# Will this change to a Trainium2 kernel pass its check?

The kernel runs 3 model parts in a row (retnet, hunyuan, clip) on the 8 cores of one Trainium2 chip. It is written with Tile and Bass and kept as a source tree under src/, which a build step joins into one file. The check builds it, runs it in the instruction-level simulator with the race detector on, and compares the outputs with a reference. The source before the change passes.

## The change

~~~diff
--- a/src/hunyuan/ffn.py
+++ b/src/hunyuan/ffn.py
@@ -5,6 +5,7 @@
 from src.common.norm import centred, feature_sum, rsqrt_ln
 from src.common.order import scoped
 from src.hunyuan.config import D, HALF, HT, KT, NT, OWN, RUN, SL
+FIRST_PIECE = 3
 HALVES = 2
 @scoped
 def centre(L):
@@ -76,12 +77,14 @@
     dst = L.hid[:, ht, 3 * hf:3 * hf + 3, :].rearrange("p i (r j) -> p r i j", r=8)
     nc.scalar.activation(dst, u[:].rearrange("p r (i j) -> p r i j", j=16), ACT.Gelu_apprx_tanh, bias=L.bup[:, ht:ht + 1])
 @scoped
-def up_first(L, meanwhile):
+def up_first(L, between, meanwhile):
     ups = [L.bank("up", [128, 8, HALF]) for _ in range(HT)]
     for kt in range(KT):
         for ht in range(HT):
             product(L.nc, ups[ht][:], [up_pair(L, 0, ht, kt)], opens=kt == 0, closes=kt == KT - 1)
-    meanwhile()
+        if kt == FIRST_PIECE - 1:
+            between(L)
+    meanwhile(L)
     for ht in range(HT):
         up_finish(L, ups[ht], 0, ht)
 @scoped
--- a/src/hunyuan/layer.py
+++ b/src/hunyuan/layer.py
@@ -10,7 +10,7 @@
     text_bias, text_copy, text_norm, text_scale, text_share, text_turn, turn_mix2,
 )
 from src.hunyuan.ffn import (
-    COLUMNS, HALVES, alloc_ffn, centre, deviation, down_columns, down_finish, down_matmul, gate_rows, hand_rows, own_gate,
+    COLUMNS, FIRST_PIECE, HALVES, alloc_ffn, centre, deviation, down_columns, down_finish, down_matmul, gate_rows, hand_rows, own_gate,
     move_gate, parts_sent, prepare_up, residual_rows, send_part, split_gate, up_first, up_second,
 )
 from src.hunyuan.loads import load_attention, load_cross, load_down, load_ffn
@@ -87,7 +87,7 @@
     load_ffn(L)
 def second_norm(L, open_next):
     centre(L)
-    for i, (k0, k1) in enumerate(((0, 3), (3, KT))):
+    for i, (k0, k1) in enumerate(((0, FIRST_PIECE), (FIRST_PIECE, KT))):
         L.block.broadcast(L.cAll[0][:, :, k0:k1, :], L.cT[:, 0, k0:k1, :], f"c{i}", repeat="R p m t -> S p R m t")
     deviation(L)
     L.block.broadcast(L.rall[:], L.rstd[:], "rall", repeat="R p t -> S p R t")
@@ -99,12 +99,13 @@
     alloc_ffn(L)
     L.warm_pe(6, 4)
     prepare_up(L)
+    up_first(L, gate, residual_rows)
+def gate(L):
     finish_mod(L, 5)
     split_gate(L)
     for g in (0, 4, 8):
         gate_rows(L, g)
     own_gate(L)
-    up_first(L, lambda: residual_rows(L))
 def open_last(L, landing, slots):
     L.recv = [L.tile("recv", [128, 8, SL], BF) for _ in range(NT)]
     L.block = L.exchange.open([*L.recv, *landing], numbered(part=NT, sent=HALVES) + slots, reads=NT, stream="last")
--- a/src/hunyuan/plan.py
+++ b/src/hunyuan/plan.py
@@ -8,7 +8,7 @@
 """
 ORDER_OUTPUT = "km0 km1 gain share f2 base w73 mix0 w71 mix1 o0 o1 o2 load"
 ORDER_CROSS = """
-cq0 bco cq1 cn0 mod3 cq2 cn1 cs0 cq3 cn2 cs1 cT0 cs2 w22 cv0 cn3 cT1 f3 cs3 w32 cv1 cT2 w22 mT0 cv2 cT3
-co0 cv3 mT1 co1 mT2 mod5 co2
+cq0 bco cq1 cn0 mod3 cq2 cn1 cs0 cq3 cn2 cs1 cT0 cs2 w22 cv0 cn3 cT1 cs3 w32 cv1 cT2 w22 mT0 cv2 cT3
+co0 cv3 mT1 co1 mT2 f3 w41 co2 mod5
 """
 
~~~

## Review

The diff moves finish_mod(L, 5), split_gate, gate_rows and own_gate from before up_first into the middle of its matmul loop, after all HT banks named up are taken. This look reads ffn.py around the hunk: which banks and tiles do up_first, gate_rows, split_gate and own_gate allocate?

~~~text
$ cat -n src/hunyuan/ffn.py | sed -n '1,80p'
1	import concourse.bass as bass
2	from src.common.handover import rows_to_dies
3	from src.common.matmul import accumulate, add_up, product, split, turn
4	from src.common.names import ACT, ALU, AX, BF, each
5	from src.common.norm import centred, feature_sum, rsqrt_ln
6	from src.common.order import scoped
7	from src.hunyuan.config import D, HALF, HT, KT, NT, OWN, RUN, SL
8	HALVES = 2
9	@scoped
10	def centre(L):
11	    nc = L.nc
12	    mean = L.bank("mean", [128, OWN])
13	    feature_sum(nc, mean[:], L.ones[:], [L.x2b[:, m, :] for m in range(KT)])
14	    for hf in range(2):
15	        ts = slice(HALF * hf, HALF * hf + HALF)
16	        centred(nc, L.cT[:, hf, :, :], mean[:, ts], L.x2T[:, :, ts], D)
17	@scoped
18	def deviation(L):
19	    nc = L.nc
20	    nc.vector.tensor_tensor(L.csq[:], L.cT[:], L.cT[:], ALU.mult)
21	    var = L.bank("var", [128, OWN])
22	    feature_sum(nc, var[:], L.ones[:], [L.csq[:, :, m, :] for m in range(KT)])
23	    rsqrt_ln(nc, L.rstd[:], var[:], 1.0 / D, L.eps)
24	def alloc_ffn(L):
25	    L.part = {}
26	    L.hid = L.tile("hid", [128, HT, NT, 128], BF)
27	    L.o = [area.tile("o", [128, SL], BF) for area in (L.areas["o_a"], L.areas["o_b"]) for _ in range(NT // 2)]
28	@scoped
29	def prepare_up(L):
30	    nc = L.nc
31	    s3, L.bup = L.tile("s3", [128, KT, 2], BF), L.tile("bup", [128, HT])
32	    split(nc, s3, L.modT[:, KT:2 * KT])
33	    bps = L.bank("bup", [128, HT, 2])
34	    for kt in range(KT):
35	        cols = [L.wup.row(kt)[:, 128 * ht:128 * ht + 128] for ht in range(HT)]
36	        accumulate(nc, [(bps[:, ht, :], w, s3[:, kt, :], ht == kt == 0, kt == KT - 1) for ht, w in enumerate(cols)])
37	        nc.vector.tensor_scalar(L.wup.row(kt), L.wup.row(kt), L.modT[:, 2 * KT + kt:2 * KT + kt + 1], None, ALU.mult)
38	    nc.vector.tensor_reduce(L.bup[:], bps[:], AX.X, ALU.add)
39	    nc.vector.tensor_tensor(L.bup[:], L.bup[:], L.vecT[:, L.vcol["b_up"]:L.vcol["b_up"] + HT], ALU.add)
40	def split_gate(L):
41	    L.gate = L.tile("gate", [128, D])
42	    L.m5 = L.tile("m5", [128, KT, 2], BF)
43	    split(L.nc, L.m5, L.modT[:, 3 * KT:4 * KT])
44	@scoped
45	def gate_rows(L, g):
46	    nc = L.nc
47	    n = min(4, KT - g)
48	    ps = L.bank("gate", [128, 4, 128])
49	    for i in range(n):
50	        product(nc, ps[:, i, :], [(L.m5[:, g + i, j:j + 1].to_broadcast([128, 128]), L.ident[:]) for j in range(2)])
51	    nc.scalar.copy(L.gate[:, 128 * g:128 * (g + n)], ps[:, 0:n, :].rearrange("p a b -> p (a b)"))
52	@scoped
53	def own_gate(L):
54	    pid = L.program.rank(L.nc.scalar)
55	    L.gsl = L.tile("gsl", [128, SL])
56	    L.nc.scalar.copy(L.gsl[:], L.gate[:, bass.ds(pid * SL, SL)])
57	@scoped
58	def residual_rows(L):
59	    nc = L.nc
60	    gb = L.tile("gb5", [128, KT])
61	    b0 = L.vcol["b_down"]
62	    nc.vector.tensor_tensor(gb[:], L.modT[:, 3 * KT:4 * KT], L.vecT[:, b0:b0 + KT], ALU.mult)
63	    xb = L.tile("xb", [128, KT, OWN], BF)
64	    nc.vector.tensor_tensor(xb[:], L.x2T[:], each(gb[:], OWN), ALU.add)
65	    for m0, m1 in ((0, 6), (6, KT)):
66	        tp = L.bank("x2", [128, 8, 128], BF)
67	        turn(nc, tp, [xb[:, m, :] for m in range(m0, m1)], L.ident)
68	        nc.scalar.copy(L.x2rows[:, 128 * m0:128 * m1], tp[0:OWN, 0:m1 - m0, :].rearrange("p a b -> p (a b)"))
69	    L.second.broadcast(L.x2tok[:], L.x2rows[:], "x2", rearrange="R (t j) (S n) -> S (R j) t n", sizes={"j": 16, "n": SL})
70	def up_pair(L, hf, ht, kt):
71	    return L.wup.row(kt)[:, 128 * ht:128 * ht + 128], L.cAll[hf][:, :, kt, :]
72	def up_finish(L, up, hf, ht):
73	    nc = L.nc
74	    u = L.scratch("u3", [128, 8, HALF])
75	    nc.vector.tensor_tensor(u[:], up[:], L.rall[:, :, HALF * hf:HALF * hf + HALF], ALU.mult)
76	    dst = L.hid[:, ht, 3 * hf:3 * hf + 3, :].rearrange("p i (r j) -> p r i j", r=8)
77	    nc.scalar.activation(dst, u[:].rearrange("p r (i j) -> p r i j", j=16), ACT.Gelu_apprx_tanh, bias=L.bup[:, ht:ht + 1])
78	@scoped
79	def up_first(L, meanwhile):
80	    ups = [L.bank("up", [128, 8, HALF]) for _ in range(HT)]
~~~

Lines 44 to 51 show that gate_rows takes one bank "gate", and line 80 shows HT banks "up" held during the loop; split_gate allocates tiles gate and m5, own_gate gsl. Hazards: PSUM bank pressure, tile placement order, mod5 order. What does layer.py allocate and order around its hunk?

~~~text
$ cat -n src/hunyuan/layer.py | sed -n '60,139p'
60	    nc.gpsimd.memset(L.vc[:, :, :, E:E + 1], 1.0)
61	    nc.gpsimd.memset(L.kc[64:128, :, :], 0.0)
62	    L.xpT = L.tile("xpT", [128, KT, OWN])
63	    L.x1T = L.tile("x1T", [128, KT, OWN])
64	    L.x1b = L.tile("x1b", [128, KT, OWN], BF)
65	    L.mixT = L.tile("mixT", [128, KT, OWN], BF)
66	    alloc_mix(L)
67	    load_attention(L)
68	    with nc.named_scope("self_attention"):
69	        run_words(L, ORDER_ATTENTION, STEPS)
70	def output(L):
71	    L.nc.scalar.preload_act_table_set("natural_log_exp_and_others")
72	    run_words(L, ORDER_OUTPUT, STEPS)
73	def open_second(L):
74	    L.rstd = L.tile("rstd", [128, OWN])
75	    L.qc = L.tile("qc", [E, H, OWN], BF)
76	    L.cT = L.tile("cT", [128, 2, KT, HALF], BF)
77	    L.x2rows = L.tile("x2rows", [OWN, D], BF)
78	    L.rall = L.tile("rall", [128, 8, OWN])
79	    L.x2tok = L.tile("x2tok", [128, NT, SL], BF)
80	    L.cAll = [L.tile("cAll", [128, 8, KT, HALF], BF) for _ in range(2)]
81	    L.block = L.exchange.open([*L.cAll, L.rall, L.x2tok], numbered(c=3) + ["rall", "x2"])
82	def cross(L):
83	    open_second(L)
84	    L.x2T = L.xpT
85	    alloc_cross(L)
86	    run_words(L, ORDER_CROSS, STEPS)
87	    load_ffn(L)
88	def second_norm(L, open_next):
89	    centre(L)
90	    for i, (k0, k1) in enumerate(((0, 3), (3, KT))):
91	        L.block.broadcast(L.cAll[0][:, :, k0:k1, :], L.cT[:, 0, k0:k1, :], f"c{i}", repeat="R p m t -> S p R m t")
92	    deviation(L)
93	    L.block.broadcast(L.rall[:], L.rstd[:], "rall", repeat="R p t -> S p R t")
94	    L.block.broadcast(L.cAll[1][:], L.cT[:, 1, :, :], "c2", repeat="R p m t -> S p R m t")
95	    load_down(L)
96	    L.second = L.block
97	    open_next()
98	    L.nc.scalar.preload_act_table(ACT.Gelu_apprx_tanh)
99	    alloc_ffn(L)
100	    L.warm_pe(6, 4)
101	    prepare_up(L)
102	    finish_mod(L, 5)
103	    split_gate(L)
104	    for g in (0, 4, 8):
105	        gate_rows(L, g)
106	    own_gate(L)
107	    up_first(L, lambda: residual_rows(L))
108	def open_last(L, landing, slots):
109	    L.recv = [L.tile("recv", [128, 8, SL], BF) for _ in range(NT)]
110	    L.block = L.exchange.open([*L.recv, *landing], numbered(part=NT, sent=HALVES) + slots, reads=NT, stream="last")
111	LAST = 3
112	RANKS = {3: -2, 4: 2.5, 5: 5}
113	def down(L, tokens, meanwhile):
114	    for tt in range(NT - LAST):
115	        down_matmul(L, tt)
116	    known_at_end(L.nc, L.recv[0:NT - LAST])
117	    for ht in range(HT):
118	        if ht % 2 == 0:
119	            finish_tile(L, ht // 2, tokens)
120	        up_second(L, ht)
121	    L.nc.scalar.preload_act_table_set("exp_and_others")
122	    move_gate(L)
123	    meanwhile()
124	    parts_sent(L, 0)
125	def finish_tile(L, tt, tokens, bank=None):
126	    down_finish(L, tt, bank)
127	    hand_rows(L, tt, tokens.get(tt))
128	def last_products(L, bank):
129	    for tt in range(NT - LAST, NT):
130	        for columns in COLUMNS:
131	            n = columns[1] - columns[0]
132	            last = {"sets": ("last_product",)} if (tt, columns) == (NT - 1, COLUMNS[-1]) else {}
133	            yield Cost(("pe", mm(n, HT)), ("act", act(n)), bank="mm", rank=RANKS[tt], **last)
134	            down_columns(L, tt, columns, bank("mm", [128, 512]))
135	        yield Cost(("pool", 0.2), join=True, sets=("part", tt), lag=6.0, rank=0)
136	        send_part(L, tt)
137	def last_sums(L, tokens, arrivals, latency, bank):
138	    for tt in range(NT - LAST, NT):
139	        event = {"sets": arrivals[tt], "lag": latency} if tt in arrivals else {}
~~~

Lines 99 to 107 give the old order alloc_ffn, prepare_up, finish_mod 5, gate, up_first; prepare_up line 37 also uses modT. The plan hunk moves the word f3, adds w41 behind it and puts mod5 behind co2; co1 and mT2 keep their order. This look reads layer.py from the import line: what do the words f, w, mod and co do?

~~~text
$ cat -n src/hunyuan/layer.py | sed -n '1,59p'
1	from src.common.exchange import numbered
2	from src.common.handover import own_rows
3	from src.common.names import ACT, BF
4	from src.common.order import known_at_end, run_words
5	from src.common.planner import Cost, act, mm
6	from src.hunyuan.attn import alloc_attention, alloc_mix, exp_scores, first_max, max_row, score_max, share_mix, weigh_values
7	from src.hunyuan.config import D, E, H, HALF, HT, KT, M_TXT, NT, OWN, RUN, SL
8	from src.hunyuan.cross import (
9	    add_b_co, alloc_cross, co_part, cq_group, cq_norm, cross_scores, cross_turn, cross_values, text_gain, text_kv,
10	    text_bias, text_copy, text_norm, text_scale, text_share, text_turn, turn_mix2,
11	)
12	from src.hunyuan.ffn import (
13	    COLUMNS, HALVES, alloc_ffn, centre, deviation, down_columns, down_finish, down_matmul, gate_rows, hand_rows, own_gate,
14	    move_gate, parts_sent, prepare_up, residual_rows, send_part, split_gate, up_first, up_second,
15	)
16	from src.hunyuan.loads import load_attention, load_cross, load_down, load_ffn
17	from src.hunyuan.mod import LATE, finish_mod, part_mod2, share_late, share_mod2
18	from src.hunyuan.oproj import o_group, residual_base, turn_mix
19	from src.hunyuan.plan import ORDER_ATTENTION, ORDER_CROSS, ORDER_HEADS, ORDER_OUTPUT
20	from src.hunyuan.qkv import (
21	    alloc_qkv_phase, ln_apply, ln_stats, qk_bias, qk_norm, qk_rms, qk_turn, qkv_matmul, turn_tiles, v_bias, v_matmul,
22	)
23	from src.hunyuan.vectors import setup_constants, turn_head_vectors, turn_vectors
24	STEPS = {
25	    "t": turn_tiles, "s": ln_stats, "a": ln_apply, "q": qkv_matmul, "v": v_matmul, "z": qk_bias, "b": v_bias, "n": qk_rms,
26	    "m": qk_norm, "k": qk_turn, "h": turn_head_vectors,
27	    "own": lambda L: own_tokens(L), "part": lambda L, _: part_mod2(L), "mod": lambda L, i: share_mod2(L) if i == 2 else share_late(L, i), "e": first_max,
28	    "E": exp_scores, "V": weigh_values, "M": score_max, "R": max_row, "X": share_mix,
29	    "w": lambda L, bank, n: L.warm_pe(bank, n), "memT": text_turn, "memC": text_copy,
30	    "kv": text_kv, "kz": text_bias, "kn": text_norm, "km": text_scale, "vec": turn_vectors, "f": finish_mod, "base": residual_base, "mix": turn_mix,
31	    "gain": text_gain, "share": text_share,
32	    "o": lambda L, i: o_group(L, 4 * i),
33	    "cq": cq_group, "bco": add_b_co, "cn": cq_norm, "cs": cross_scores, "cT": cross_turn, "cv": cross_values,
34	    "load": load_cross, "sg": split_gate, "mT": turn_mix2, "co": co_part,
35	}
36	def early_exchanges(L):
37	    L.m2 = L.tile("m2", [128, 8, KT])
38	    return [L.m2], ["m2", "m2_read"]
39	def open_first(L):
40	    L.late = {i: L.tile(f"late{i}", [128, 8, n * KT]) for i, n in LATE.items()}
41	    L.Kall = L.tile("Kall", [128, 8, 2, M_TXT], BF)
42	    L.Vall = L.tile("Vall", [128, 8, 2, 2, E + 1], BF)
43	    L.mixg = [L.tile(f"mixg{hf}", [HALF, 8, SL], BF) for hf in range(2)]
44	    L.own = L.tile("own", [OWN, D], BF)
45	    landing = [*L.late.values(), L.Kall, L.Vall, *L.mixg, L.own]
46	    L.block = L.first = L.exchange.open(landing, ["m3", "m5", "own", "k", "v", "mix0", "mix1"], reads=1, stream="ffn")
47	def own_tokens(L):
48	    own_rows(L.block, L.own[:], L.x, "own", RUN)
49	    L.block.release("own")
50	def prepare(L):
51	    alloc_qkv_phase(L)
52	    setup_constants(L)
53	def heads(L, more):
54	    alloc_attention(L)
55	    run_words(L, ORDER_HEADS, STEPS | more)
56	def attention(L):
57	    nc = L.nc
58	    L.kc = L.tile("kc", [128, 2, M_TXT], BF)
59	    L.vc = L.tile("vc", [128, 2, 2, E + 1], BF)
~~~

The diff names banks by L.bank and words by finish_mod and mod5. The hazards named so far are PSUM pressure, tile order and modulation order. Where in src are bank, the modulation steps, the words and the scopes defined and used?

~~~text
$ grep -rnE 'finish_mod|def bank|def scoped|def run_words|w41|w32|modT\b.*=|"mod|mod_|\.bank =|def fetch|PSUM' src
src/retnet/config.py:44:        self.bank = Banks(self.arena, "retnet")
src/hunyuan/config.py:27:    "hrows": "early", "m01": "m01", "mod01": "m01", "m2": "m2", "own": "own", "memx": "memx", "memT": "memT", "w_ck": "w_ck", "w_cv": "w_cv",
src/hunyuan/config.py:46:        self.bank = Banks(self.arena, "hunyuan")
src/hunyuan/layer.py:17:from src.hunyuan.mod import LATE, finish_mod, part_mod2, share_late, share_mod2
src/hunyuan/layer.py:27:    "own": lambda L: own_tokens(L), "part": lambda L, _: part_mod2(L), "mod": lambda L, i: share_mod2(L) if i == 2 else share_late(L, i), "e": first_max,
src/hunyuan/layer.py:30:    "kv": text_kv, "kz": text_bias, "kn": text_norm, "km": text_scale, "vec": turn_vectors, "f": finish_mod, "base": residual_base, "mix": turn_mix,
src/hunyuan/layer.py:102:    finish_mod(L, 5)
src/hunyuan/plan.py:11:cq0 bco cq1 cn0 mod3 cq2 cn1 cs0 cq3 cn2 cs1 cT0 cs2 w22 cv0 cn3 cT1 f3 cs3 w32 cv1 cT2 w22 mT0 cv2 cT3
src/hunyuan/vectors.py:11:    L.modT = L.tile("modT", [128, 66])
src/hunyuan/mod.py:23:def mod_matmuls(L, pieces, cols, part, at_once=None):
src/hunyuan/mod.py:25:    ps = L.bank("mod", [128, len(pieces) * n, 2])
src/hunyuan/mod.py:36:def mod_matvec(L, pieces, cols, part):
src/hunyuan/mod.py:37:    for _ in mod_matmuls(L, pieces, cols, part):
src/hunyuan/mod.py:39:def mod_finish(L, every, dst, bias):
src/hunyuan/mod.py:46:    L.mod01 = L.tile("mod01", [128, 2 * KT])
src/hunyuan/mod.py:48:    return mod_matmuls(L, L.wm01, [slice(t, D, KT) for t in range(KT)], L.part01[:], at_once=2)
src/hunyuan/mod.py:53:def finish_mod01(L):
src/hunyuan/mod.py:54:    mod_finish(L, L.m01[:], L.mod01[:], L.b01[:].rearrange("p i t -> p (i t)"))
src/hunyuan/mod.py:58:    mod_matvec(L, L.wm2, COLS, L.part2[:])
src/hunyuan/mod.py:66:    mod_matvec(L, L.wm[i], COLS, part[:])
src/hunyuan/mod.py:68:def finish_mod(L, i):
src/hunyuan/mod.py:70:    mod_finish(L, L.m2[:] if i == 2 else L.late[i][:], L.modT[:, at], L.vecT[:, at])
src/hunyuan/loads.py:33:    L.wm01, plan = plan_wmod(L, "mod01_", 0, 22 * 128, L.areas["w_mod01"], pieces=2)
src/hunyuan/loads.py:62:    L.wm2, plan = plan_wmod(L, "mod2_", 22 * 128, 11 * 128, L.areas["w_mod2"])
src/hunyuan/loads.py:70:    L.wm[3], mod = plan_wmod(L, "mod3_", 33 * 128, 22 * 128, L.areas["w_mod345"], pieces=2)
src/hunyuan/loads.py:75:    L.wm[5], mod = plan_wmod(L, "mod5_", 55 * 128, 11 * 128, L.areas["w_mod345"])
src/schedule.py:13:from src.hunyuan.mod import finish_mod01, matmuls_mod01, mod01_tiles, mod2_sent, natural_log, share_mod01, silu_cond
src/schedule.py:52:    finish_mod01(h)
src/common/arena.py:18:    def bank(self, name, shape, dtype, b):
src/common/order.py:13:def run_words(layer, order, steps):
src/common/order.py:22:def scoped(fn):
src/common/memory.py:96:        "cond": "4", "mod": "6055", "heads": "7", "tp": "012", "qk": "34", "vv": "56", "tq": "7", "first_max": "013501351701",
src/clip/config.py:78:        self.bank = GivenBanks(self.arena, "clip")
src/clip/project.py:8:QUADRANTS = "other quadrants of the PSUM bank"
~~~

The words f, w and co are finish_mod, warm_pe and co_part; mod is share_mod2 for 2 and share_late otherwise. The grep pointed to memory.py line 96, a table of bank digits per name. Which digits do gate, up, bup and co have?

~~~text
$ cat -n src/common/memory.py | sed -n '66,135p'
66	    "hunyuan up": """
67	        fixed h.w_up h.gathered h.part h.w_down h.gate h.hid h.recv h.t4 h.xb h.u3 h.second2 h.x2tok h.kept_b h.vectors
68	        h.o_a c.xn_a
69	        c.tokens_a c.w_qkv c.masks c.rows c.tokens_bc c.cols c.other c.w_o_first""",
70	    "hunyuan down": """
71	        fixed h.part_c h.gsl2 h.o_a h.o_b h.part h.w_down h.part_b h.hid h.recv h.t4 h.x2tok h.kept_b h.vectors
72	        c.h0 c.hid c.x c.mix c.own c.temp c.smask c.probs c.pt c.xn_a
73	        c.tokens_a c.w_qkv c.masks c.rows c.tokens_bc c.cols c.other c.w_o_first""",
74	    "clip start": """
75	        fixed h.o_a h.o_b c.xn c.tokens_a c.h0 c.hid c.x c.hm c.mix c.own c.cols c.other c.w_o_first c.w_qkv c.masks c.rows
76	        c.tokens_bc c.yall c.ha""",
77	    "clip": """
78	        fixed h.o_a h.o_b c.late c.ln c.h0 c.hid c.x c.hm c.mix c.own c.cols c.w_up c.w_down c.other c.smask c.pt c.probs
79	        c.y c.recv c.temp c.w_qkv c.masks c.rows c.w_o c.yall c.ha""",
80	}
81	def check(stage, names):
82	    full = {"r": "retnet", "h": "hunyuan", "c": "clip"}
83	    spans = [(*AREAS[".".join(full.get(part, part) for part in name.split("."))], name) for name in names.split()]
84	    spans.sort()
85	    for (at, size, name), (start, _, other) in zip(spans, [*spans[1:], (END, 0, "the end")]):
86	        assert at % 32 == 0 and at + size <= start, (stage, name, other)
87	for item in STAGES.items():
88	    check(*item)
89	BANKS = {
90	    "retnet": {
91	        "v_ps": "076000", "g_ps": "543226", "qk_ps": "212613", "st_ps": "27175724", "mix_ps": "045341", "mixT_ps": "534660",
92	        "o_ps": "175767", "x1_ps": "532323", "u_ps": "454545", "hidT_ps": "111113", "d_ps": "0270" + 4 * "0267" + "6734",
93	        "sum_ps": "7",
94	    },
95	    "hunyuan": {
96	        "cond": "4", "mod": "6055", "heads": "7", "tp": "012", "qk": "34", "vv": "56", "tq": "7", "first_max": "013501351701",
97	        "s": "017010101017017017", "st": "24", "pv": "6", "memT": "62", "kT": "6", "vectors": "0",
98	        "own": "12", "mixT": "3", "acc": "012", "cq": "01", "css": "2", "cs": "34730147", "ctp": "5", "cpv": "6", "m2T": "2",
99	        "co": "017", "mean": "3", "gate": "56", "var": "4", "bup": "7", "up": "012345", "x2": "67", "dn": "012345",
100	    },
101	    "clip": {"t": "120", "mm": "345", "s": "67"},
102	}
~~~

Line 96 of memory.py holds bank digits per name, and the grep also pointed to arena.py line 18, def bank. How does that function map the digit to PSUM, and does taking a bank wait on or refuse one still live?

~~~text
$ cat -n src/common/arena.py | sed -n '1,60p'
1	from src.common.memory import AREAS, BANKS, END
2	from src.common.names import F32
3	BANK = 2048
4	def size_of(shape, dtype):
5	    size = 4 if dtype == F32 else 2
6	    for n in shape[1:]:
7	        size *= n
8	    return -(-size // 32) * 32
9	class Arena:
10	    def __init__(self, tc, stack):
11	        self.sbuf = stack.enter_context(tc.sbuf_pool(name="arena", bufs=1))
12	        self.psum = stack.enter_context(tc.psum_pool(name="banks", bufs=1))
13	        self.serial = 0
14	    def at(self, name, shape, dtype, offset):
15	        assert offset + size_of(shape, dtype) <= END, name
16	        self.serial += 1
17	        return self.sbuf.tile(shape, dtype, name=f"{name}_{self.serial}", offset=offset)
18	    def bank(self, name, shape, dtype, b):
19	        self.serial += 1
20	        return self.psum.tile(shape, dtype, name=f"{name}_{self.serial}", offset=BANK * b)
21	class Banks:
22	    def __init__(self, arena, layer):
23	        self.arena, self.plan = arena, BANKS[layer]
24	        self.taken = dict.fromkeys(self.plan, 0)
25	    def __call__(self, name, shape, dtype=F32):
26	        k, self.taken[name] = self.taken[name], self.taken[name] + 1
27	        return self.arena.bank(name, shape, dtype, int(self.plan[name][k % len(self.plan[name])]))
28	class GivenBanks(Banks):
29	    given = ()
30	    def __call__(self, name, shape, dtype=F32):
31	        b, *self.given = self.given
32	        assert str(b) in self.plan[name], name
33	        return self.arena.bank(name, shape, dtype, b)
34	class Ring:
35	    def __init__(self, arena, name, first, size, n, shape, dtype):
36	        self.arena, self.name, self.first, self.size, self.n = arena, name, first, size, n
37	        self.shape, self.dtype, self.turn = shape, dtype, 0
38	    def next(self, shape=None, dtype=None):
39	        shape, dtype = shape or self.shape, dtype or self.dtype
40	        assert size_of(shape, dtype) <= self.size, self.name
41	        k, self.turn = self.turn, (self.turn + 1) % self.n
42	        return self.arena.at(self.name, shape, dtype, self.first + k * self.size)
43	class Area:
44	    def __init__(self, arena, name):
45	        self.arena, self.name = arena, name
46	        self.start, self.size = AREAS[name]
47	        self.used, self.rings = 0, {}
48	    def take(self, name, size, at=None):
49	        if at is None:
50	            at, self.used = self.used, self.used + size
51	        assert at + size <= self.size, (self.name, name, at, size, self.size)
52	        return self.start + at
53	    def tile(self, name, shape, dtype, at=None):
54	        return self.arena.at(name, shape, dtype, self.take(name, size_of(shape, dtype), at))
55	    def ring(self, name, shape, dtype, n, at=None, room=None):
56	        size = room or size_of(shape, dtype)
57	        return Ring(self.arena, name, self.take(name, n * size, at), size, n, shape, dtype)
58	    def turn(self, name, shape, dtype, n=2, room=None):
59	        if name not in self.rings:
60	            self.rings[name] = self.ring(name, shape, dtype, n, room=room)
~~~

The grep pointed to mod.py lines 23 to 70 for the modulation matmuls, share_late and finish_mod. Which engine does finish_mod use, which columns of modT does it write for 3 and 5, and what does share_late send?

~~~text
$ cat -n src/hunyuan/mod.py | sed -n '1,72p'
1	from src.common.matmul import accumulate, product, split
2	from src.common.names import ACT, ALU, AX, BF
3	from src.common.order import scoped
4	from src.hunyuan.config import D, KT, SL
5	COLS = [slice(128 * j, 128 * j + 128) for j in range(KT)]
6	@scoped
7	def silu_cond(L):
8	    nc = L.nc
9	    c = L.bank("cond", [128, 2])
10	    product(nc, c[:, 0:1], [(L.cond[0:1, 0:128], L.ones[0:1, 0:1])])
11	    product(nc, c[0:48, 1:2], [(L.cond[0:1, 128:SL], L.ones[0:1, 0:1])])
12	    t = L.tile("silt", [128, 2])
13	    L.sil = L.tile("sil", [128, 2, 2], BF)
14	    nc.vector.memset(t[:], 0.0)
15	    nc.scalar.activation(t[:, 0:1], c[:, 0:1], ACT.Tanh, scale=0.5)
16	    nc.scalar.activation(t[0:48, 1:2], c[0:48, 1:2], ACT.Tanh, scale=0.5)
17	    nc.vector.tensor_scalar(t[:], t[:], 0.5, 0.5, ALU.mult, ALU.add)
18	    nc.vector.tensor_tensor(t[:, 0:1], t[:, 0:1], c[:, 0:1], ALU.mult)
19	    nc.vector.tensor_tensor(t[0:48, 1:2], t[0:48, 1:2], c[0:48, 1:2], ALU.mult)
20	    split(nc, L.sil, t[:])
21	def natural_log(L):
22	    L.nc.scalar.preload_act_table_set("natural_log_exp_and_others")
23	def mod_matmuls(L, pieces, cols, part, at_once=None):
24	    nc, n = L.nc, len(cols)
25	    ps = L.bank("mod", [128, len(pieces) * n, 2])
26	    for k, rows in ((0, 128), (1, 48)):
27	        slots = [(ps[:, i * n + j, :], w[k][:, c], L.sil[0:rows, k, :], i + j + k == 0, k == 1)
28	                 for i, w in enumerate(pieces) for j, c in enumerate(cols)]
29	        step = at_once if at_once and k == 0 else len(slots)
30	        for at in range(0, len(slots), step):
31	            accumulate(nc, slots[at:at + step])
32	            if step < len(slots):
33	                yield
34	    nc.vector.tensor_reduce(part, ps[:], AX.X, ALU.add)
35	@scoped
36	def mod_matvec(L, pieces, cols, part):
37	    for _ in mod_matmuls(L, pieces, cols, part):
38	        pass
39	def mod_finish(L, every, dst, bias):
40	    nc = L.nc
41	    nc.vector.tensor_reduce(dst, every.rearrange("p r t -> p t r"), AX.X, ALU.add)
42	    nc.vector.tensor_tensor(dst, dst, bias, ALU.add)
43	def mod01_tiles(L):
44	    L.m01 = L.tile("m01", [128, 8, 2 * KT])
45	    L.part01 = L.tile("part01", [128, 2 * KT])
46	    L.mod01 = L.tile("mod01", [128, 2 * KT])
47	def matmuls_mod01(L):
48	    return mod_matmuls(L, L.wm01, [slice(t, D, KT) for t in range(KT)], L.part01[:], at_once=2)
49	def share_mod01(L, block, matmuls):
50	    for _ in matmuls:
51	        pass
52	    block.broadcast(L.m01[:], L.part01[:], "m01", repeat="R p t -> S p R t")
53	def finish_mod01(L):
54	    mod_finish(L, L.m01[:], L.mod01[:], L.b01[:].rearrange("p i t -> p (i t)"))
55	    L.nc.vector.tensor_scalar(L.mod01[:, KT:], L.mod01[:, KT:], 1.0, None, ALU.add)
56	def part_mod2(L):
57	    L.part2 = L.tile("part2", [128, KT])
58	    mod_matvec(L, L.wm2, COLS, L.part2[:])
59	def share_mod2(L):
60	    L.rows_block.broadcast(L.m2[:], L.part2[:], "m2", read="m2_read", repeat="R p t -> S p R t")
61	def mod2_sent(L):
62	    L.rows_block.wait_reads("m2_read", 1, [L.part2])
63	LATE = {3: 2, 5: 1}
64	def share_late(L, i):
65	    part = L.tile(f"part{i}", [128, LATE[i] * KT])
66	    mod_matvec(L, L.wm[i], COLS, part[:])
67	    L.first.broadcast(L.late[i][:], part[:], f"m{i}", repeat="R p t -> S p R t")
68	def finish_mod(L, i):
69	    at = slice((i - 2) * KT, (i - 2 + LATE.get(i, 1)) * KT)
70	    mod_finish(L, L.m2[:] if i == 2 else L.late[i][:], L.modT[:, at], L.vecT[:, at])
~~~

Memory.py line 99 gives gate banks 5, 6, 5 in turn and up banks 0 to 5; arena.py line 20 places by offset with no own test. Mod.py line 70 writes modT on the vector engine. How many up banks does HT in config make live?

~~~text
$ grep -rnE '\bHT\b.*=|\bKT\b.*=|\bHALF\b.*=|\bNT\b.*=|^D\b|^D,|def warm_pe|\.modT\[|\bexecution_priority|\.release\(|\.gate\b|\.gsl\b|\.m5\b|"gate"|"gsl"|"m5"' src/hunyuan
src/hunyuan/config.py:6:KT = D // 128
src/hunyuan/config.py:7:NT = T // 128
src/hunyuan/config.py:10:HT = HID // 128
src/hunyuan/config.py:13:HALF = OWN // 2
src/hunyuan/config.py:32:    "mix2": "cross", "x2b": "cross", "csq": "cross", "gate": "gate", "hid": "hid", "xb": "xb", "recv": "recv",
src/hunyuan/config.py:47:    def warm_pe(self, bank, n):
src/hunyuan/layer.py:46:    L.block = L.first = L.exchange.open(landing, ["m3", "m5", "own", "k", "v", "mix0", "mix1"], reads=1, stream="ffn")
src/hunyuan/layer.py:49:    L.block.release("own")
src/hunyuan/layer.py:110:    L.block = L.exchange.open([*L.recv, *landing], numbered(part=NT, sent=HALVES) + slots, reads=NT, stream="last")
src/hunyuan/layer.py:133:            yield Cost(("pe", mm(n, HT)), ("act", act(n)), bank="mm", rank=RANKS[tt], **last)
src/hunyuan/plan.py:2:D t01 s2 a2 q0 Y4 s3 z0 n0 a3 q1 Y5 stores t23 z1 n1 h q2 k0 s4 part2 mod2 z2 n2 a4 q3 t4 k1 s5 z3 a5 q4 k2 n3 open z4 t5 n4
src/hunyuan/mod.py:48:    return mod_matmuls(L, L.wm01, [slice(t, D, KT) for t in range(KT)], L.part01[:], at_once=2)
src/hunyuan/mod.py:70:    mod_finish(L, L.m2[:] if i == 2 else L.late[i][:], L.modT[:, at], L.vecT[:, at])
src/hunyuan/ffn.py:32:    split(nc, s3, L.modT[:, KT:2 * KT])
src/hunyuan/ffn.py:37:        nc.vector.tensor_scalar(L.wup.row(kt), L.wup.row(kt), L.modT[:, 2 * KT + kt:2 * KT + kt + 1], None, ALU.mult)
src/hunyuan/ffn.py:41:    L.gate = L.tile("gate", [128, D])
src/hunyuan/ffn.py:42:    L.m5 = L.tile("m5", [128, KT, 2], BF)
src/hunyuan/ffn.py:43:    split(L.nc, L.m5, L.modT[:, 3 * KT:4 * KT])
src/hunyuan/ffn.py:48:    ps = L.bank("gate", [128, 4, 128])
src/hunyuan/ffn.py:50:        product(nc, ps[:, i, :], [(L.m5[:, g + i, j:j + 1].to_broadcast([128, 128]), L.ident[:]) for j in range(2)])
src/hunyuan/ffn.py:51:    nc.scalar.copy(L.gate[:, 128 * g:128 * (g + n)], ps[:, 0:n, :].rearrange("p a b -> p (a b)"))
src/hunyuan/ffn.py:55:    L.gsl = L.tile("gsl", [128, SL])
src/hunyuan/ffn.py:56:    L.nc.scalar.copy(L.gsl[:], L.gate[:, bass.ds(pid * SL, SL)])
src/hunyuan/ffn.py:62:    nc.vector.tensor_tensor(gb[:], L.modT[:, 3 * KT:4 * KT], L.vecT[:, b0:b0 + KT], ALU.mult)
src/hunyuan/ffn.py:112:    L.nc.scalar.copy(gsl[:], L.gsl[:])
src/hunyuan/ffn.py:113:    L.gsl = gsl
src/hunyuan/ffn.py:128:    nc.vector.tensor_tensor(t, total, L.gsl[:], ALU.mult)
src/hunyuan/oproj.py:9:    nc.vector.tensor_tensor(L.gb[:], L.modT[:, 0:KT], L.vecT[:, L.vcol["b_o"]:L.vcol["b_o"] + KT], ALU.mult)
src/hunyuan/oproj.py:34:    nc.vector.tensor_tensor(u[:, 0:n, :], acc[:, 0:n, :], each(L.modT[:, g:g + n], OWN), ALU.mult)
~~~

Arena.py line 20 takes PSUM tiles from a psum_pool with an explicit offset, so whether a live tile there is waited for, released or refused is decided in the library. Where does lib handle offset overlap and release of tiles?

~~~text
$ grep -rnE 'overlap|use.after.release|released|[Dd]eadlock' lib/concourse
(library or docs, not printed)
~~~

The grep of src/hunyuan placed HT = HID // 128 in config.py, not yet its value; the library grep was too wide but pointed to slot waits and a deadlock exception in tile_scheduler.py, lines 119 to 146. What do the docs say of a tile at an explicit offset and its slot's release?

~~~text
$ grep -rnE '(offset=|explicit offset|same offset|bytes).*(release|live|wait|overlap|earlier tile)|(release|deadlock).*(offset|slot|tile)' docs
(library or docs, not printed)
~~~

The gate's digits 5, 6, 5 and the up digits 0 to 5 clash only if six up banks are live in the loop. Config.py lines 10, 13 and 47, named by the grep, define HT, HALF and warm_pe: is HT six, and which bank does warm_pe write?

~~~text
$ cat -n src/hunyuan/config.py | sed -n '1,62p'
1	from src.common.arena import Banks
2	from src.common.matmul import warm
3	from src.common.names import EVERY, F32
4	from src.common.program import Stages
5	T, D, H, E = 768, 1408, 16, 88
6	KT = D // 128
7	NT = T // 128
8	M_TXT, D_TXT = 256, 1024
9	HID = 6144 // 8
10	HT = HID // 128
11	SL = D // 8
12	OWN = T // 8
13	HALF = OWN // 2
14	RUN = 16
15	SCALE = 0.106600358
16	EPS = 1e-6
17	def input_shard_spec():
18	    cols, rows, vec = (None, EVERY), (EVERY, None), (EVERY,)
19	    return {
20	        "cond": cols, "w_mod": rows,
21	        "w_q": cols, "w_k": cols, "w_v": cols, "b_q": vec, "b_k": vec, "b_v": vec,
22	        "w_ck": cols, "w_cv": cols, "b_ck": vec, "b_cv": vec,
23	        "w_up": cols, "b_up": vec, "w_down": rows,
24	    }
25	AREA_OF = {
26	    "cond": "early", "b01": "early", "bqkv": "early", "sil": "early", "part01": "early",
27	    "hrows": "early", "m01": "m01", "mod01": "m01", "m2": "m2", "own": "own", "memx": "memx", "memT": "memT", "w_ck": "w_ck", "w_cv": "w_cv",
28	    "vrows": "vectors", "bckv": "vectors",
29	    "Kall": "kept_a", "Vall": "kept_a", "mixg": "kept_a", "kc": "kept_a", "vc": "kept_a", "x1T": "kept_a",
30	    "x1b": "kept_a", "mixT": "kept_a", "qT": "heads", "kT": "heads", "V": "heads", "hT": "hT",
31	    "qc": "second1", "cT": "second1", "x2rows": "second2", "rall": "second2", "x2tok": "x2tok", "cAll": "gathered",
32	    "mix2": "cross", "x2b": "cross", "csq": "cross", "gate": "gate", "hid": "hid", "xb": "xb", "recv": "recv",
33	    "part_a": "part", "part_b": "part_b", "part_c": "part_c", "gsl2": "gsl2",
34	    "": "kept_b",
35	}
36	ROTATING = {
37	    "xh": ("xn", 4), "pt": ("pt", 3), "mix": ("mix", 2), "u": ("kept_a", 2), "p": ("cross", 2), "cpt": ("cross", 2),
38	    "q2": ("cross", 2), "u3": ("u3", 3), "t4": ("t4", 1),
39	    **{name: ("kept_b", 2) for name in ("sq", "rec", "cneg", "crec")}, "lnst": ("kept_b", 3), "z": ("kept_b", 3),
40	    **{name: ("kept_b", 4) for name in ("ss", "zn", "neg", "negb")},
41	}
42	PLACED = "w_o_a w_o_b w_mod01 w_mod2 w_mod345 w_qkv w_cq w_co_a w_co_b w_up w_down o_a o_b"
43	class Layer(Stages):
44	    def __init__(self, program, ins, out):
45	        super().__init__(program, "hunyuan", ins, out, AREA_OF, ROTATING, PLACED.split())
46	        self.bank = Banks(self.arena, "hunyuan")
47	    def warm_pe(self, bank, n):
48	        warm(self.nc, self.arena.bank("warm", [128, 512], F32, bank)[:], self.wide[:, 0:128], self.wide[:], n)
~~~

Config.py gives HT = 768 // 128 = 6, so up takes all banks 0 to 5 and the first gate bank, 5, is live at kt 2. The docs grep pointed to 02-tile.md line 48: hand-placed tiles may overlap and waits are added. What does a later tile's first write wait for when the earlier tile has further writes?

~~~text
$ cat -n docs/trainium-docs/programming-models/02-tile.md | sed -n '34,96p'
(library or docs, not printed)
~~~

Page 02-tile.md line 48 answers: a hand-placed tile's first write waits until the last use of tiles written earlier on its bytes. So the first gate product waits on every use of the bank-5 up tile. Whether the scheduler keeps program order on the matmul engine was not read and stays open. What does the check give?

## Verdict

1. The change runs finish_mod(L, 5), split_gate, three gate_rows and own_gate inside up_first's loop after kt 2, and moves f3 later in ORDER_CROSS, with w41 added behind it and mod5 put behind co2.
2. f3: mod.py 68-70 writes modT columns KT to 3*KT; the grep of src/hunyuan shows their readers at ffn.py 32 and 37 in prepare_up, which still follows cross. Closed. Columns 3*KT to 4*KT are read in split_gate and residual_rows, both after finish_mod 5. Closed.
3. SBUF: up_first itself takes only banks before it calls between, and no tile from there to meanwhile, so m5, gsl, gb5 and xb keep their allocation order (arena.py 48-54). Closed.
4. w41 writes bank 4 (config.py 47-48); tiles earlier there, if any, have likely had their last use. Not traced further.
5. PSUM: HT = 768 // 128 = 6, so up takes banks 0 to 5 (memory.py 99) at ffn.py 80. Gate takes 5, 6, 5. Before, the gate copies (ffn.py 51) preceded the first up write. Now up[5] is written for kt 0 to 2, then gate wants bank 5, while up[5] still has kt 3 to 10 and up_finish ahead.
6. By 02-tile.md line 48 gate's first write waits for up[5]'s last use, yet the later up products stand behind it in program order. If that order is kept, neither can go. Open: the scheduler might reorder; weighed as less likely. Deadlock.

Forecast: deadlock.

## The check

~~~text
tile_stack_retnet_hunyuan_clip_b.py: 50 modules, 3135 lines
E   concourse.bass_interp.DeadlockException: Deadlock detected!
E   Tile gate_686_4616 (needed by I-4617, InstMatmult from src/common/matmul.py:6) is waiting for a slot of tag 'offset=10240 bytes=2048 bufs=1 align_bytes=32' of pool 'banks' (bufs=1); all of that tag's slots are held by up_683_4590.
E   If the tiles on a line above must be live at the same time, raise bufs= for their tag or give some of them another tag.
E   If tiles on the same bytes must be live at the same time, give one of them other bytes, for example with offset= or a larger ring window.
Core 0 deadlocked waiting for tile slot gate_686_4616 (space=PSUM, bytes=262144, tag=Some("offset=10240 bytes=2048 bufs=1 align_bytes=32_banks_98")) in I-4617
(cores stuck: [0]; every core's waits and its program are in check.log)
1 failed
~~~

## Finding the cause

The open question of order came out as a cycle: gate_686 waits for the bank at offset 10240 held by up_683. Banks 6 and 7 lie outside up's digits 0 to 5. This look lists bank and warm-up users in src/hunyuan: who else takes banks 6 and 7 between prepare_up and residual_rows?

~~~text
$ grep -rnE 'bank\("|warm_pe\(|bank=' src/hunyuan
src/hunyuan/cross.py:10:    L.memp[g] = tp = L.bank("memT", [128, 4, 256], BF)
src/hunyuan/cross.py:21:        L.kv = L.bank("s", [128, 2, SL])
src/hunyuan/cross.py:41:    tq = L.bank("kT", [128, 2, 2, 128], BF)
src/hunyuan/cross.py:61:    acc = L.bank("cq", [128, 4, OWN])
src/hunyuan/cross.py:79:    ss = L.bank("css", [OWN, 4])
src/hunyuan/cross.py:89:        s = L.bank("cs", [OWN, 2, M_TXT])
src/hunyuan/cross.py:103:    tp = L.bank("ctp", [128, 8, OWN], BF)
src/hunyuan/cross.py:110:    pv = L.bank("cpv", [OWN, 4, E + 1])
src/hunyuan/cross.py:119:    tp = L.bank("m2T", [128, 8, OWN], BF)
src/hunyuan/cross.py:126:        L.co = [L.bank("co", [128, 4, OWN]) for _ in range(3)]
src/hunyuan/config.py:47:    def warm_pe(self, bank, n):
src/hunyuan/config.py:48:        warm(self.nc, self.arena.bank("warm", [128, 512], F32, bank)[:], self.wide[:, 0:128], self.wide[:], n)
src/hunyuan/layer.py:29:    "w": lambda L, bank, n: L.warm_pe(bank, n), "memT": text_turn, "memC": text_copy,
src/hunyuan/layer.py:100:    L.warm_pe(6, 4)
src/hunyuan/layer.py:126:def finish_tile(L, tt, tokens, bank=None):
src/hunyuan/layer.py:134:            yield Cost(("pe", mm(n, HT)), ("act", act(n)), bank="mm", rank=RANKS[tt], **last)
src/hunyuan/layer.py:135:            down_columns(L, tt, columns, bank("mm", [128, 512]))
src/hunyuan/layer.py:141:        yield Cost(("pe", 0.8), ("dve", 0.8), bank="t", needs=[("part", tt)], rank=0, **event)
src/hunyuan/layer.py:142:        finish_tile(L, tt, tokens, bank("t", [128, SL]))
src/hunyuan/attn.py:11:def score_max(L, n, part, i, bank="s"):
src/hunyuan/attn.py:23:    row = L.bank("s", [128, 384])
src/hunyuan/attn.py:34:    st = L.bank("st", [128, 2, 512])
src/hunyuan/attn.py:42:        u["pv"] = L.bank("pv", [128, 3, E + 1])
src/hunyuan/vectors.py:15:    ps = L.bank("heads", [128, 1, 32], BF)
src/hunyuan/vectors.py:25:    ps = L.bank("vectors", [128, 1, 96], BF)
src/hunyuan/mod.py:9:    c = L.bank("cond", [128, 2])
src/hunyuan/mod.py:25:    ps = L.bank("mod", [128, len(pieces) * n, 2])
src/hunyuan/ffn.py:13:    mean = L.bank("mean", [128, OWN])
src/hunyuan/ffn.py:22:    var = L.bank("var", [128, OWN])
src/hunyuan/ffn.py:34:    bps = L.bank("bup", [128, HT, 2])
src/hunyuan/ffn.py:49:    ps = L.bank("gate", [128, 4, 128])
src/hunyuan/ffn.py:67:        tp = L.bank("x2", [128, 8, 128], BF)
src/hunyuan/ffn.py:81:    ups = [L.bank("up", [128, 8, HALF]) for _ in range(HT)]
src/hunyuan/ffn.py:92:    up = L.bank("up", [128, 8, HALF])
src/hunyuan/ffn.py:108:        down_columns(L, tt, columns, L.bank("dn", [128, 512]))
src/hunyuan/ffn.py:118:def down_finish(L, tt, bank=None):
src/hunyuan/qkv.py:25:        tp = L.bank("tp", [128, 1024], BF)
src/hunyuan/qkv.py:41:    qk = L.acc[tt] = L.bank("qk", [128, 2, SL])
src/hunyuan/qkv.py:42:    vv = None if tt == LAST else L.bank("vv", [128, SL])
src/hunyuan/qkv.py:51:    L.vv[tt] = L.bank("vv", [128, SL])
(44 lines in all)
~~~

The lines answer: after prepare_up's bup in bank 7 (ffn.py line 34) and warm_pe in bank 6 (layer.py line 100), the next taker of 6 and 7 in src/hunyuan apart from the gate itself is x2 at ffn.py line 67, after the gate. Can the gate then use digits 67 and let the change run?

The message names gate_686, wanted by a matmul at offset 10240, which is 5 * 2048, bank 5, held by up_683. In memory.py line 99 gate has the digits 56 and up 012345. HT is 6, so up_first takes all of banks 0 to 5 before its loop. The change's line between(L), at kt 2, runs gate_rows, whose first take is bank 5. That first write waits for up_683's last use, but the products for kt 3 to 10 and up_finish follow it in program order, so the build finds a cycle. Banks 6 and 7 are free there: warm-up and bup are used earlier, and x2 comes later in residual_rows.

~~~diff
--- a/src/common/memory.py
+++ b/src/common/memory.py
@@ -96,7 +96,7 @@
         "cond": "4", "mod": "6055", "heads": "7", "tp": "012", "qk": "34", "vv": "56", "tq": "7", "first_max": "013501351701",
         "s": "017010101017017017", "st": "24", "pv": "6", "memT": "62", "kT": "6", "vectors": "0",
         "own": "12", "mixT": "3", "acc": "012", "cq": "01", "css": "2", "cs": "34730147", "ctp": "5", "cpv": "6", "m2T": "2",
-        "co": "017", "mean": "3", "gate": "56", "var": "4", "bup": "7", "up": "012345", "x2": "67", "dn": "012345",
+        "co": "017", "mean": "3", "gate": "67", "var": "4", "bup": "7", "up": "012345", "x2": "67", "dn": "012345",
     },
     "clip": {"t": "120", "mm": "345", "s": "67"},
 }
~~~

The gate takes banks 6, 7 and 6 while up holds 0 to 5. Each waits only for earlier uses in program order, so the build likely finds no cycle and the check passes. A second fault in the moved f3 or mod5 would show as another message.

~~~text
tile_stack_retnet_hunyuan_clip_b.py: 50 modules, 3135 lines
Relative error of output 0 in the simulator: 4.580e-03
Relative error of output 1 in the simulator: 5.366e-03
Relative error of output 2 in the simulator: 6.734e-03
1 passed
~~~

## Why

The change calls gate_rows inside up_first's loop, after kt 2. HT is 6, so the up tiles already hold banks 0 to 5 (src/common/memory.py, line 99), and the first gate tile takes bank 5. The products for kt 3 to 10 and up_finish still had to use the up tile there. The build stopped with "Deadlock detected!": gate_686_4616 waited for offset 10240, which is 5 times 2048, held by up_683_4590. Changing the gate digits from 56 to 67, and nothing else, made the check pass; this bears out the shared bank as the cause.

In these runs, gate on bank 5 held when its use came before up's first write in program order and failed between up's products, while gate on banks 6 and 7 held between them.

Read before the verdict: src/hunyuan/ffn.py:1-80, src/hunyuan/layer.py:60-139, src/hunyuan/layer.py:1-59, src/common/memory.py:66-135, src/common/arena.py:1-60, src/hunyuan/mod.py:1-72, src/hunyuan/config.py:1-62, docs/trainium-docs/programming-models/02-tile.md:34-96.
